# Will this change to a Trainium2 kernel pass its check?

The kernel runs 3 model parts in a row (eva02, sana, gemma270) on the 8 cores of one Trainium2 chip. It is written with Tile and Bass and kept as a source tree under src/, which a build step joins into one file. The check builds it, runs it in the instruction-level simulator with the race detector on, and compares the outputs with a reference. The source before the change passes.

## The change

~~~diff
--- a/src/common/arena.py
+++ b/src/common/arena.py
@@ -7,7 +7,7 @@
     "const": 10624,
     "ring": SLOT_BYTES * SLOTS,
     "early": 34816,
-    "mail": 15616,
+    "mail": 15680,
 }
 REGIONS["work"] = END - BASE - sum(REGIONS.values())
 def region_start(name):
--- a/src/common/exchange.py
+++ b/src/common/exchange.py
@@ -1,5 +1,5 @@
 from concourse.replica_groups import get_cc_xor_peer_info, get_hbm_peer
-from src.common.arena import WIDTH
+from src.common.arena import FP32, WIDTH
 ARMS, CORES = 128, 8
 ENGINES = 8
 def route_to_first(logical):
@@ -32,6 +32,9 @@
         m.nc.gpsimd.remote_dma_broadcast_einops(out, in_, remote_sem=there, local_sem=here, **pattern)
         self.sent[name] = (here, m.nc.gpsimd.remote_dma_broadcast_local_sem_inc, None)
         return (there, 16, None)
+    def hello(self):
+        out = self.box("hello", [128, 8, 2], FP32)
+        self.spread("hello", out, self.m.const["zero"][:, 0:2], [self.m.const["ones_at"]], repeat="R p c -> S p R c")
     def to_peer(self, name, out, in_, after):
         m, g = self.m, self.m.nc.gpsimd
         there, here = self.semaphores(name)
--- a/src/eva02/attend.py
+++ b/src/eva02/attend.py
@@ -1,4 +1,5 @@
 from concourse import mybir
+from src.common import warm
 from src.eva02 import peaks
 OP = mybir.AluOpType
 ACT = mybir.ActivationFunctionType
@@ -58,10 +59,12 @@
 def run(m, L, cols, after_rows):
     for tile in range(8):
         peaks.find(m, L, 0, tile, 2 * (tile % 3))
+        warm.keep(m, 7, 1)
         if tile == 4:
             peaks.to_row(m, L, 0, 0, 6)
-    peaks.find(m, L, 1, 0, 4, False)
+    peaks.score(m, L, 1, 0, 4)
     peaks.to_row(m, L, 0, 1, 7)
+    peaks.reduce(m, L, 1, 0, 4, False)
     after_rows()
     scores(m, L, 0)
     scores(m, L, 1)
--- a/src/eva02/layer.py
+++ b/src/eva02/layer.py
@@ -15,7 +15,7 @@
         m.dve.mark(m.nc.vector.memset(L.zhT[0 : C.OLD, g, C.HID_KT - 1, :], 0.0))
 def begin(m, L):
     L.rstd_at, L.z_at, L.turned, L.hT_at = {}, {}, {}, {0: [], 1: []}
-    L.raw_at, L.products_at, L.turn_free, L.turns, L.arm_at, L.row_at, L.peak_at, L.mix_at = {}, {}, [None, None], 0, {}, {}, {}, {}
+    L.scored, L.raw_at, L.products_at, L.turn_free, L.turns, L.arm_at, L.row_at, L.peak_at, L.mix_at = {}, {}, {}, [None, None], 0, {}, {}, {}, {}
     L.p_at, L.p_free = [None] * 3, [None] * 3
 def projections(m, L, cols):
     act, dve = m.act, m.dve
--- a/src/eva02/peaks.py
+++ b/src/eva02/peaks.py
@@ -1,20 +1,24 @@
 from concourse import mybir
 OP = mybir.AluOpType
 ROW = (64, 0)
-def find(m, L, h, tile, pair, whole=True):
-    q, k, v = L.arm["q"], L.arm["k"], m.nc.vector
-    done = []
+def score(m, L, h, tile, pair):
+    q, k = L.arm["q"], L.arm["k"]
     for half in range(2):
         m.pe.wait(L.arm_at["q", tile // 4], L.arm_at["k", half])
         m.bank_wait(pair + half)
         rhs = k[:, h, half * 512 : half * 512 + 512]
-        done.append(m.pe.mark(m.nc.tensor.matmul(m.psum.bank(pair + half), q[:, h, tile * 128 : (tile + 1) * 128], rhs, start=True, stop=True)))
+        inst = m.nc.tensor.matmul(m.psum.bank(pair + half), q[:, h, tile * 128 : (tile + 1) * 128], rhs, start=True, stop=True)
+        L.scored[h, tile, half] = m.pe.mark(inst)
+def reduce(m, L, h, tile, pair, whole):
     for half in range(1 if whole else 2):
-        m.dve.wait(done[1] if whole else done[half])
+        m.dve.wait(L.scored[h, tile, 1 if whole else half])
         src = m.psum.banks(pair, 2).rearrange("p a b -> p (a b)") if whole else m.psum.bank(pair + half)
-        mark = m.dve.mark(v.tensor_reduce(L.peak[:, h, tile, half : half + 1], src, mybir.AxisListType.X, OP.max))
+        mark = m.dve.mark(m.nc.vector.tensor_reduce(L.peak[:, h, tile, half : half + 1], src, mybir.AxisListType.X, OP.max))
         m.bank_free(mark, *((pair, pair + 1) if whole else (pair + half,)))
     L.peak_at[h, tile] = mark
+def find(m, L, h, tile, pair, whole=True):
+    score(m, L, h, tile, pair)
+    reduce(m, L, h, tile, pair, whole)
 def to_row(m, L, h, half, bank):
     tiles = range(half * 4, half * 4 + 4)
     four = slice(half * 4, half * 4 + 4)
--- a/src/eva02/project.py
+++ b/src/eva02/project.py
@@ -26,7 +26,7 @@
         L.mo.piece(half, L.x1[:, cols], done)
         warm.keep(m, 7, 4, marks[half], done)
     L.mo.close(C.EPS)
-    warm.keep(m, 7, 4, L.mo.joined)
+    warm.keep(m, 7, 2, L.mo.joined)
 def turn_own(m, L, cols):
     m.act.wait(cols.ready)
     m.dve.wait(cols.ready)
--- a/src/sana/layer.py
+++ b/src/sana/layer.py
@@ -3,16 +3,18 @@
 def run(m, L, cols, rows, meanwhile):
     L.m1.close(C.EPS)
     warm.keep(m, 7, 4)
-    warm.keep(m, 7, 4, L.m1.joined)
+    warm.keep(m, 7, 2, L.m1.joined)
     norm_in.turned(m, L, cols)
     m.dve.mark(m.nc.vector.memset(L.part, 0.0))
     qkv.keys(m, L, rows)
     qkv.values(m, L, rows)
     qkv.state(m, L)
     got = mix.trade(m, L)
-    qkv.queries(m, L, cols)
+    qkv.queries(m, L, cols, meanwhile)
     mix.total(m, L, got)
-    meanwhile()
+    meanwhile(3)
+    warm.keep(m, 7, 4)
+    warm.keep(m, 7, 8, got)
     mix.shares(m, L)
     ffn.clear_old(m, L)
     project.project(m, L, rows)
--- a/src/sana/mix.py
+++ b/src/sana/mix.py
@@ -21,20 +21,17 @@
             rows, at = slice(32 * j, 32 * j + 32), slice(g * C.WITH_SUM, (g + 1) * C.WITH_SUM)
             inst[j] = t.matmul(m.psum.bank(j)[:, at], L.qT[rows, g, :], L.state[rows, at], start=True, stop=True)
     done = [m.pe.mark(i) for i in inst]
-    sums = [m.psum.bank(j, C.STATE).rearrange("p (g e) -> p g e", e=C.WITH_SUM) for j in range(4)]
-    for j in range(4):
-        m.dve.wait(done[j])
-        mark = m.dve.mark(v.tensor_scalar(L.den[:, j, :], sums[j][:, :, C.HEAD], C.MIX_EPS, None, OP.add))
-    m.dve.wait(mark)
+    sums = m.psum.banks(0, 4)[:, :, 0 : C.STATE].rearrange("p j (g e) -> p j g e", e=C.WITH_SUM)
+    m.dve.wait(*done)
+    m.dve.wait(m.dve.mark(v.tensor_scalar(L.den, sums[:, :, :, C.HEAD], C.MIX_EPS, None, OP.add)))
     m.dve.wait(m.dve.mark(v.reciprocal(L.den, L.den)))
-    out = L.mix.rearrange("p (g j e) -> p g j e", j=4, e=C.HEAD)
-    for j in range(4):
-        over = L.den[:, j, :].unsqueeze(2).to_broadcast([128, C.GROUPS, C.HEAD])
-        mark = m.dve.mark(v.tensor_tensor(out[:, :, j, :], sums[j][:, :, 0 : C.HEAD], over, OP.mult))
-        m.bank_free(mark, j)
+    out = L.mix.rearrange("p (g j e) -> p j g e", j=4, e=C.HEAD)
     L.mixT_at = []
-    for bank, lane, ks in ((4, m.act, range(0, 5)), (5, m.dve, range(5, 9))):
-        done = turn.blocks(m, bank, [L.mix[:, k * 128 : (k + 1) * 128] for k in ks], [mark])
-        src = m.psum.half_words(bank, len(ks) * 128).rearrange("p (k t) -> p k t", t=128)
-        L.mixT_at.append(turn.out_plain(m, lane, L.mixT[:, ks[0] : ks[-1] + 1, :], src, bank, done))
+    for bank, lane, a, b in ((4, m.act, 0, 4), (5, m.dve, 4, 9)):
+        over = L.den[:, :, a:b].unsqueeze(3).to_broadcast([128, 4, b - a, C.HEAD])
+        mark = m.dve.mark(v.tensor_tensor(out[:, :, a:b, :], sums[:, :, a:b, 0 : C.HEAD], over, OP.mult))
+        turned = turn.blocks(m, bank, [L.mix[:, k * 128 : (k + 1) * 128] for k in range(a, b)], [mark])
+        src = m.psum.half_words(bank, (b - a) * 128).rearrange("p (k t) -> p k t", t=128)
+        L.mixT_at += [turn.out_plain(m, lane, L.mixT[:, a:b, :], src, bank, turned)] * (b - a)
+    m.bank_free(mark, 0, 1, 2, 3)
 
--- a/src/sana/project.py
+++ b/src/sana/project.py
@@ -8,7 +8,7 @@
     for c in range(C.CHUNKS):
         w = m.stream.use(f"s_o{c}")
         a, b = c * C.CHUNK, (c + 1) * C.CHUNK
-        done = dense.group(m, c, C.CHUNK, lambda k: L.mixT[:, k, :], lambda k: w[:, k, :], range(C.KT), rows.row("sana_b_o", a, b), lambda k: L.mixT_at)
+        done = dense.group(m, c, C.CHUNK, lambda k: L.mixT[:, k, :], lambda k: w[:, k, :], range(C.KT), rows.row("sana_b_o", a, b), lambda k: L.mixT_at[k])
         m.stream.done(f"s_o{c}", done)
         m.dve.wait(done)
         for lo, hi in ((a, min(b, C.Y_WIDTH)), (C.Y_WIDTH, b)):
@@ -19,7 +19,7 @@
         L.m2.piece(c, L.x1[:, a:b], mark)
     warm.keep(m, 7, 4, mark)
     L.m2.close(C.EPS)
-    warm.keep(m, 7, 4, L.m2.joined)
+    warm.keep(m, 7, 2, L.m2.joined)
 def turned(m, L, cols):
     m.act.wait(cols.ready)
     m.dve.wait(cols.ready)
--- a/src/sana/qkv.py
+++ b/src/sana/qkv.py
@@ -34,7 +34,7 @@
     m.dve.wait(m.pe.mark(inst))
     L.part_at = m.dve.mark(m.nc.vector.tensor_copy(L.part[:, 0 : C.STATE], m.psum.bank(6, C.STATE)))
     m.bank_free(L.part_at, 6)
-def queries(m, L, cols):
+def queries(m, L, cols, between):
     L.qT_at = []
     for c in range(C.CHUNKS):
         w = m.stream.use(f"s_q{c}")
@@ -46,4 +46,5 @@
             mark = m.act.mark(m.nc.scalar.activation(L.qT[:, c * 3 + t, :], src, ACT.Relu, bias=cols.col("sana_b_q", c * 3 + t), scale=1.0))
         m.bank_free(mark, c)
         L.qT_at.append(mark)
+        between(c)
 
--- a/src/schedule.py
+++ b/src/schedule.py
@@ -40,6 +40,7 @@
         tokens.load_trig(m, E)
         tokens.load_all(m, E)
         consts.build(m)
+        m.exchange.hello()
         for x in (cols, scols, gcols):
             x.clear()
         cols.load(m.act)
@@ -65,10 +66,11 @@
         there = [m.exchange.to_first("y0", y0_all, E.y, E.y_at)]
     with m.section("sana"):
         m.preload("Gelu_apprx_tanh")
-        def while_state_travels():
-            gemma_tables.build(m, G, gcols)
-            for i in range(len(cache.GROUPS)):
-                cache.turn_keys(m, G, i, 3 + i % 4, (m.act, m.dve)[i % 2])
+        def while_state_travels(i):
+            if i == 3:
+                return gemma_tables.build(m, G, gcols)
+            for n in range(3 * i, 3 * i + 3):
+                cache.turn_keys(m, G, n, 4 + n % 3, m.dve)
         sana.run(m, S, scols, rows, while_state_travels)
         m.stream.issue()
         m.exchange.await_at_first(there[0], y0_all)
~~~

## Review

The diff adds hello() to src/common/exchange.py, a broadcast into a new box, called in src/schedule.py before the column loads. This read of exchange.py is to show how box places memory, how spread builds its semaphores and what it waits on, and who must wait on a sent broadcast.

~~~text
$ cat -n src/common/exchange.py | sed -n '1,80p'
1	from concourse.replica_groups import get_cc_xor_peer_info, get_hbm_peer
2	from src.common.arena import WIDTH
3	ARMS, CORES = 128, 8
4	ENGINES = 8
5	def route_to_first(logical):
6	    peer = get_cc_xor_peer_info(logical, logical % CORES)
7	    mask, kept = peer.peer_dma_mask, 0
8	    for bit in range(16):
9	        if mask >> bit & 1 and kept.bit_count() < ENGINES:
10	            kept |= 1 << bit
11	    assert kept.bit_count() == ENGINES
12	    return peer.peer_pid, peer.peer_routing_id, kept
13	class Exchange:
14	    PAIR_ENGINES = 16
15	    def __init__(self, m):
16	        self.m = m
17	        self.at = 0
18	        self.sent = {}
19	    def box(self, name, shape, dtype):
20	        n = WIDTH[dtype]
21	        for d in shape[1:]:
22	            n *= d
23	        t = self.m.sbuf.place(name, shape, dtype, "mail", self.at)
24	        self.at += -(-n // 32) * 32
25	        return t
26	    def semaphores(self, name):
27	        return self.m.tc.alloc_semaphore(f"{name}_there"), self.m.tc.alloc_semaphore(f"{name}_here")
28	    def spread(self, name, out, in_, after, **pattern):
29	        m = self.m
30	        there, here = self.semaphores(name)
31	        m.pool.wait(*after)
32	        m.nc.gpsimd.remote_dma_broadcast_einops(out, in_, remote_sem=there, local_sem=here, **pattern)
33	        self.sent[name] = (here, m.nc.gpsimd.remote_dma_broadcast_local_sem_inc, None)
34	        return (there, 16, None)
35	    def to_peer(self, name, out, in_, after):
36	        m, g = self.m, self.m.nc.gpsimd
37	        there, here = self.semaphores(name)
38	        m.pool.wait(*after)
39	        for arm in g.switch_core_id(n=ARMS):
40	            peer = get_hbm_peer(arm.pa)
41	            assert peer.peer_dma_mask.bit_count() == self.PAIR_ENGINES
42	            g.remote_dma(out, in_, there, here, peer.peer_pid, peer.peer_routing_id, peer.peer_dma_mask)
43	        self.sent[name] = (here, self.PAIR_ENGINES, None)
44	        return (there, self.PAIR_ENGINES, None)
45	    def to_first(self, name, whole, in_, after):
46	        m, g = self.m, self.m.nc.gpsimd
47	        there, here = self.semaphores(name)
48	        m.pool.wait(*after)
49	        for arm in g.switch_core_id(n=ARMS):
50	            rank = arm.logical % CORES
51	            if rank:
52	                g.remote_dma(whole[rank * 128 : (rank + 1) * 128, :], in_, there, here, *route_to_first(arm.logical))
53	            else:
54	                g.sem_inc(here, ENGINES)
55	        self.sent[name] = (here, ENGINES, None)
56	        m.named.append(whole)
57	        return there
58	    def await_at_first(self, there, whole):
59	        m, s = self.m, self.m.nc.sync
60	        total = (CORES - 1) * ENGINES
61	        s.wait_ge(there, (s.partition_id() == 0) * total)
62	        s.clobber_nop([s.lower_ap(whole)])
63	        m.also[m.sp.mark(s.nop())] = [whole]
64	    def settle(self, *arrivals):
65	        self.m.pool.wait(*self.sent.values(), *arrivals)
~~~

Boxes lie one after another in the mail region from offset 0 (lines 19-25); spread waits on Pool for its after list and returns an arrival semaphore that hello discards; settle waits on the sent entries and the passed arrivals. Named in the diff, src/schedule.py is read to see what stands around hello, what settle is passed, and how the kernel ends.

~~~text
$ cat -n src/schedule.py | sed -n '22,101p'
22	def program(tc, ins, outs):
23	    nc = tc.nc
24	    y0_all = nc.dram_tensor("y0_all", [1024, 1024], outs[0].dtype)[:, :]
25	    y1_all = nc.dram_tensor("y1_all", [1024, 1152], outs[0].dtype)[:, :]
26	    m = Machine(tc, ins)
27	    m.stream, m.exchange = Stream(m), Exchange(m)
28	    m.stream.plan(eva_loads(ins) + sana_loads(ins) + gemma_loads(ins))
29	    E = EvaPlan(m)
30	    S = SanaPlan(m, E.y)
31	    G = GemmaPlan(m, S.y)
32	    shelf = Shelf(m.sbuf, "c", "const")
33	    consts.place(m, shelf)
34	    cols = consts.Columns(m, shelf, "e", EVA_COLS)
35	    scols = consts.Columns(m, shelf, "s", SANA_COLS)
36	    gcols = consts.Columns(m, shelf, "g", gemma_cols())
37	    rows = consts.Rows(m, shelf, 2496)
38	    with m.section("eva02"):
39	        consts.load(m, m.act)
40	        tokens.load_trig(m, E)
41	        tokens.load_all(m, E)
42	        consts.build(m)
43	        for x in (cols, scols, gcols):
44	            x.clear()
45	        cols.load(m.act)
46	        eva02.begin(m, E)
47	        eva02.fill(m, E)
48	        tokens.tables(m, E)
49	        cols.turn(3)
50	        eva02.projections(m, E, cols)
51	        attend.run(m, E, cols, rows.clear)
52	        m.preload("Silu")
53	        m.stream.issue(upto=m.stream.loads[14].name)
54	        load_cache(m, G, "k", E.early_free)
55	        tokens.load_own(m, E)
56	        rows.load(m.sp, ROWS)
57	        scols.load(m.sp)
58	        gcols.load(m.sp)
59	        project.trade(m, E)
60	        scols.turn(3)
61	        gcols.turn(4)
62	        eva02.rest(m, E, cols, rows, lambda half, mark: norm_in.moments(m, S, half, mark))
63	        load_cache(m, G, "v", [E.recv_at])
64	        m.stream.issue(upto="s_up0")
65	        there = [m.exchange.to_first("y0", y0_all, E.y, E.y_at)]
66	    with m.section("sana"):
67	        m.preload("Gelu_apprx_tanh")
68	        def while_state_travels():
69	            gemma_tables.build(m, G, gcols)
70	            for i in range(len(cache.GROUPS)):
71	                cache.turn_keys(m, G, i, 3 + i % 4, (m.act, m.dve)[i % 2])
72	        sana.run(m, S, scols, rows, while_state_travels)
73	        m.stream.issue()
74	        m.exchange.await_at_first(there[0], y0_all)
75	    store(nc, outs[0], y0_all, E.y)
76	    with m.section("gemma270_attention"):
77	        m.preload("Exp")
78	        there.append(m.exchange.to_first("y1", y1_all, S.y, [S.y_at]))
79	        gemma.attention(m, G, S.y_at)
80	        m.exchange.await_at_first(there[1], y1_all)
81	    store(nc, outs[1], y1_all, S.y)
82	    with m.section("gemma270_rest"):
83	        m.preload("Gelu_apprx_tanh")
84	        gemma.rest(m, G)
85	        m.exchange.settle()
86	    nc.sync.dma_start(out=outs[2][:, :], in_=G.rows[0:16, :])
~~~

settle at schedule.py line 85 gets no arrivals, so those lines wait only on the sent side of hello. Open hazards so far: the unwaited arrival, hello's source, the box end in mail, the smaller work region, and Pool order. Machine, built at line 26, is read for waits, marks, bank guards, sections and what is cleared.

~~~text
$ cat -n src/common/machine.py | sed -n '1,80p'
1	from contextlib import contextmanager
2	from concourse import mybir
3	from src.common import arena
4	class Lane:
5	    def __init__(self, tc, engine, name):
6	        self.e = engine
7	        self.sem = tc.alloc_semaphore(f"{name}_count")
8	        self.n, self.seen, self.section = 0, {}, None
9	    def enter(self, section):
10	        self.n, self.section = 0, section
11	        self.seen = {k: v for k, v in self.seen.items() if k[1] is None}
12	    def mark(self, inst):
13	        inst.then_inc(self.sem, 1)
14	        self.n += 1
15	        return (self.sem, self.n, self.section)
16	    @property
17	    def so_far(self):
18	        return (self.sem, self.n, self.section)
19	    def wait(self, *marks):
20	        for m in marks:
21	            if isinstance(m, list):
22	                self.wait(*m)
23	            elif m is not None and m[2] in (None, self.section):
24	                sem, value, section = m
25	                key = (id(sem), section)
26	                if self.seen.get(key, 0) < value:
27	                    self.e.wait_ge(sem, value)
28	                    self.seen[key] = value
29	class Batch:
30	    def __init__(self, tc, name):
31	        self.sem = tc.alloc_semaphore(name)
32	        self.n = 0
33	    def add(self, lane, out, in_):
34	        lane.e.dma_start(out=out, in_=in_).then_inc(self.sem, 16)
35	        self.n += 16
36	    @property
37	    def all(self):
38	        return (self.sem, self.n, None)
39	class Machine:
40	    def __init__(self, tc, ins):
41	        nc = tc.nc
42	        self.tc, self.nc, self.ins = tc, nc, ins
43	        self.pe = Lane(tc, nc.tensor, "pe")
44	        self.act = Lane(tc, nc.scalar, "act")
45	        self.dve = Lane(tc, nc.vector, "dve")
46	        self.pool = Lane(tc, nc.gpsimd, "pool")
47	        self.sp = Lane(tc, nc.sync, "sp")
48	        self.lanes = (self.pe, self.act, self.dve, self.pool, self.sp)
49	        self.sbuf = arena.Sbuf(nc)
50	        self.psum = arena.Psum(nc)
51	        self.const = {}
52	        self.stream = None
53	        self.exchange = None
54	    @contextmanager
55	    def section(self, name):
56	        done = {}
57	        for lane in self.lanes:
58	            lane.enter(name)
59	        self.psum.free = [None] * 8
60	        before = {i.name for i in self.nc.all_instructions()}
61	        with self.tc.tile_critical(name=name, done=done):
62	            self.also, self.named = {}, []
63	            yield self
64	            body = [i for i in self.nc.all_instructions() if i.name not in before]
65	            mine = [*self.sbuf.touched(body), self.psum.t[:], *self.named]
66	            for lane in self.lanes[:4]:
67	                if lane.n:
68	                    done[(lane.sem, lane.n)] = mine
69	            for (sem, value, _), tensors in self.also.items():
70	                done[(sem, value)] = tensors
71	    def preload(self, function):
72	        self.nc.scalar.preload_act_table(getattr(mybir.ActivationFunctionType, function))
73	    def bank_wait(self, bank):
74	        self.pe.wait(self.psum.free[bank])
75	    def bank_free(self, mark, *banks):
76	        for b in banks:
77	            self.psum.free[b] = mark
~~~

Machine's waits skip marks of other sections (line 23), and a section hands Tile the four engine counts (lines 66-68); hello's arrival is in neither. No semaphore clear shows there. The grep follows hello's operands zero and ones_at, and the tiles placed in each region, to show what ordered the source, who lies in mail, and what turn_keys may overlay.

~~~text
$ grep -rnE '\"zero\"|ones_at|\.box\(|place\(|\.spread\(|zeros? ?=|Shelf\(' src
src/sana/mix.py:6:    return m.exchange.spread("shares", L.shares, L.part, [L.part_at], rearrange="R p (S c) -> S p R c")
src/sana/mix.py:11:    L.state_at = m.exchange.spread("state", L.state, L.total, [m.dve.mark(inst)], repeat="R p c -> S p (R c)")
src/sana/plan.py:9:        w = Shelf(m.sbuf, "s", "work")
src/sana/plan.py:20:        w2 = Shelf(m.sbuf, "s", "work", mark)
src/sana/plan.py:25:        w3 = Shelf(m.sbuf, "s", "work", mark)
src/sana/plan.py:30:        self.hT_peer = m.exchange.box("s_hT_peer", [128, C.KT, 128], BF16)
src/sana/plan.py:31:        self.part_peer = m.exchange.box("s_part_peer", [128, C.D], BF16)
src/sana/plan.py:32:        self.shares = m.exchange.box("s_shares", [128, 8, C.SHARE], FP32)
src/sana/plan.py:33:        self.state = m.exchange.box("s_state", [128, 8 * C.SHARE], BF16)
src/sana/qkv.py:16:        mark = m.act.mark(m.nc.scalar.activation(L.k[:, c * C.CHUNK : (c + 1) * C.CHUNK], m.psum.bank(c, C.CHUNK), ACT.Relu, bias=m.const["zero"][:, 0:1]))
src/schedule.py:32:    shelf = Shelf(m.sbuf, "c", "const")
src/schedule.py:33:    consts.place(m, shelf)
src/common/norm.py:6:    m.pool.wait(m.dve.mark(m.nc.vector.tensor_scalar(out, var, eps, None, OP.add)), m.const["ones_at"])
src/common/arena.py:26:    def place(self, name, shape, dtype, region, offset):
src/common/arena.py:45:        t = self.sbuf.place(f"{self.prefix}_{name}", shape, dtype, self.region, self.at)
src/common/stream.py:11:        ring = m.sbuf.place("ring", [128, arena.SLOTS, arena.SLOT_BYTES // 2], BF16, "ring", 0)
src/common/consts.py:12:def place(m, shelf):
src/common/consts.py:18:    for name, n, dtype in (("ones", 128, BF16), ("ones32", 128, FP32), ("zero", 8, FP32), ("minus_half", 16, FP32), ("spare", 8, FP32)):
src/common/consts.py:30:    for name, value in (("ones", 1.0), ("ones32", 1.0), ("zero", 0.0), ("minus_half", -0.5)):
src/common/consts.py:31:        c["ones_at"] = m.pool.mark(nc.gpsimd.memset(c[name], value))
src/common/consts.py:32:    m.pool.wait(c["ones_at"])
src/common/exchange.py:23:        t = self.m.sbuf.place(name, shape, dtype, "mail", self.at)
src/gemma270/project.py:25:    L.all_at = m.exchange.spread(
src/gemma270/rms.py:9:    m.pe.wait(after, m.const["ones_at"])
src/gemma270/plan.py:9:        self.k = s.place("g_k", [128, C.SEQS, C.TILES, 2, 128], BF16, "early", 0)
src/gemma270/plan.py:10:        self.v = s.place("g_v", [128, C.SEQS, C.TILES, 2, 128], BF16, "early", 17408)
src/gemma270/plan.py:11:        w = Shelf(s, "g", "work", 35840)
src/gemma270/plan.py:43:        self.all = m.exchange.box("g_all", [128, 8, C.KT, 2], FP32)
src/gemma270/plan.py:44:        self.parts = m.exchange.box("g_parts", [128, 8, C.KT * C.TOKENS], FP32)
src/gemma270/ffn.py:31:    done = m.act.mark(m.nc.scalar.activation(flat, m.psum.bank(0, 2 * N), ACT.Gelu_apprx_tanh, bias=m.const["zero"][:, 0:1]))
src/gemma270/ffn.py:48:    got = m.exchange.spread("parts", L.parts, flat, [done], repeat="R p c -> S p R c")
src/gemma270/attend.py:20:    m.pe.wait(done, m.const["ones_at"])
src/gemma270/attend.py:54:    L.p_at = m.act.mark(m.nc.scalar.activation(L.p.rearrange(flat), L.s.rearrange(flat), ACT.Exp, bias=m.const["zero"][:, 0:1], scale=C.SCORE_SCALE))
src/build.py:20:    return SRC.parent / (module.replace(".", "/") + ".py")
src/build.py:47:        self.prefix = "" if name == "src.main" else name.removeprefix("src.").replace(".", "_") + "__"
src/build.py:181:    def place(name):
src/build.py:186:                place(x)
src/build.py:191:            place(name)
src/build.py:195:        where.append((len(out), name.replace(".", "/") + ".py"))
src/eva02/project.py:7:    L.recv_at = m.exchange.spread("mix", L.recv, L.mixT, L.mixT_at, rearrange="R p (S t) -> S p R t")
(52 lines in all)
~~~

zero is memset before ones_at's final value on Pool (consts.py 30-32), and Pool waits for that value at consts.py line 32, so hello's source is written before Pool reaches the broadcast. The wait on arrival stays the open question: this grep of lib/ for the broadcast, remote semaphores and end-of-kernel clears is to find which files decide whether an unawaited remote increment may be reported.

~~~text
$ grep -rnE 'remote_dma_broadcast|remote_sem|sem_clear|clear_sem|semaphore race|free_semaphore|release_semaphore|def alloc_semaphore' lib/concourse
(library or docs, not printed)
~~~

The grep pointed to lib/concourse/tile_rust.pyi lines 734-751 for semaphore allocation and freeing, and race_detector.pyi lines 165 and 210 for remote increments; whether an unawaited one is reported is not yet shown. The stub around 734 is read to learn whether hello's two semaphores are cleared at close, and what must hold then.

~~~text
$ cat -n lib/concourse/tile_rust.pyi | sed -n '724,765p'
(library or docs, not printed)
~~~

The earlier grep in lib/ also pointed to race_detector.pyi lines 165 and 210, whose names concern remote semaphores, and what the clear at close needs is still unread. This read is to show what the detector requires between a remote increment that no core waits for and a clear of the same semaphore at the end.

~~~text
$ cat -n lib/concourse/race_detector.pyi | sed -n '150,229p'
(library or docs, not printed)
~~~

The allocation stub says that a semaphore from alloc_semaphore is cleared and freed at the close of the context, unless a critical section has freed it before with free_semaphores; the race detector lines just read do not state the ordering rule. This grep of docs/ is to find what page states how a remote increment must be waited for before that clear.

~~~text
$ grep -rnE '(remote|arriv|peer|other core).*(clear|unwaited|barrier|in flight|never wait|not wait)|clear.*(remote|arriv|in flight|peer|other core)' docs
(library or docs, not printed)
~~~

The end-of-kernel clear rule was not stated by the lines found. hello is now the first remote transfer, so this grep over src/ is to show where a barrier stands and what follows settle.

~~~text
$ grep -rnE 'barrier|settle|replica|TileContext|exit|\.sent|collective|pool\.wait|clear_sem|turn_keys|len\(GROUPS|GROUPS =|CHUNKS =' src
src/sana/config.py:5:CHUNKS = D // CHUNK
src/sana/config.py:10:GROUPS = HEADS // 4
src/sana/plan.py:28:        self.sent = w3.put("sent", [128, C.D], BF16)
src/sana/ffn.py:46:        inst = (m.nc.scalar.copy if lane is m.act else m.nc.vector.tensor_copy)(L.sent[:, cols], m.psum.bank(base + c, C.CHUNK))
src/sana/ffn.py:49:    L.part_at = m.exchange.to_peer("s_part", L.part_peer, L.sent, sent)
src/schedule.py:71:                cache.turn_keys(m, G, i, 3 + i % 4, (m.act, m.dve)[i % 2])
src/schedule.py:85:        m.exchange.settle()
src/common/norm.py:6:    m.pool.wait(m.dve.mark(m.nc.vector.tensor_scalar(out, var, eps, None, OP.add)), m.const["ones_at"])
src/common/consts.py:32:    m.pool.wait(c["ones_at"])
src/common/exchange.py:1:from concourse.replica_groups import get_cc_xor_peer_info, get_hbm_peer
src/common/exchange.py:18:        self.sent = {}
src/common/exchange.py:31:        m.pool.wait(*after)
src/common/exchange.py:33:        self.sent[name] = (here, m.nc.gpsimd.remote_dma_broadcast_local_sem_inc, None)
src/common/exchange.py:38:        m.pool.wait(*after)
src/common/exchange.py:43:        self.sent[name] = (here, self.PAIR_ENGINES, None)
src/common/exchange.py:48:        m.pool.wait(*after)
src/common/exchange.py:55:        self.sent[name] = (here, ENGINES, None)
src/common/exchange.py:64:    def settle(self, *arrivals):
src/common/exchange.py:65:        self.m.pool.wait(*self.sent.values(), *arrivals)
src/gemma270/tables.py:5:    dve.wait(cols.ready, m.exchange.sent["mix"])
src/gemma270/rms.py:17:    m.pool.wait(mean)
src/gemma270/cache.py:3:GROUPS = [(b, t, min(t + 4, C.TILES)) for b in range(C.SEQS) for t in range(0, C.TILES, 4)]
src/gemma270/cache.py:4:def turn_keys(m, L, group, bank, lane):
src/build.py:53:                sys.exit(f"{path_of(name)}:{n.lineno}: import src modules at the top of the file, by full path")
src/build.py:59:                            sys.exit(f"{path_of(name)}:{n.lineno}: write 'import {a.name} as x'")
src/build.py:74:            sys.exit(f"{at}: {self.name} has no name {name}")
src/build.py:161:            sys.exit(f"no such module: {name}")
src/eva02/config.py:7:HID_CHUNKS = HID // CHUNK
src/eva02/layer.py:6:    pool.wait(pool.so_far)
src/eva02/layer.py:10:            pool.wait(pool.mark(g.memset(L.arm[n][other, h, :], value)))
~~~

src/ holds no line naming a barrier, and schedule.py line 85 is the caller of settle shown by that list, so hello_there has no wait in the diff or in those lines. The earlier grep pointed to 02-tile.md lines 174 and 436 for increments from other cores and the clear; what does the page require around the clear?

~~~text
$ cat -n docs/trainium-docs/programming-models/02-tile.md | sed -n '415,450p'
(library or docs, not printed)
~~~

Lines 415-450 concern loops and do not state the close rule for a foreign increment, so that question stays open against hello. turn_keys now runs among the queries: gemma270/plan.py line 11 begins a work shelf at 35840. Which Gemma tiles lie there?

~~~text
$ cat -n src/gemma270/plan.py | sed -n '1,48p'
1	from src.common.arena import BF16, FP32, Shelf
2	from src.common.machine import Batch
3	from src.common.stream import Load
4	from src.gemma270 import config as C
5	class Plan:
6	    def __init__(self, m, y1):
7	        self.y1 = y1
8	        s = m.sbuf
9	        self.k = s.place("g_k", [128, C.SEQS, C.TILES, 2, 128], BF16, "early", 0)
10	        self.v = s.place("g_v", [128, C.SEQS, C.TILES, 2, 128], BF16, "early", 17408)
11	        w = Shelf(s, "g", "work", 35840)
12	        self.one_plus = w.put("one_plus", [128, 20], FP32)
13	        self.gain = w.put("gain", [128, 5, 2], FP32)
14	        self.rot = w.put("rot", [128, 2, 5, 2], FP32)
15	        self.xT = w.put("xT", [128, C.KT, 2], FP32)
16	        self.sq = w.put("sq", [128, 80], FP32)
17	        self.rstd = w.put("rstd", [128, 5], FP32)
18	        self.diag = w.put("diag", [128, 6, 16], FP32)
19	        self.tmp = w.put("tmp", [128, 80], FP32)
20	        self.h = w.put("h", [128, C.KT, 2], BF16)
21	        self.qkv = w.put("qkv", [128, 12, 2], FP32)
22	        self.a = w.put("a", [128, 5, 2, 2], FP32)
23	        self.b = w.put("b", [128, 5, 2, 2], FP32)
24	        self.q16 = w.put("q16", [128, 2, 2, 4], BF16)
25	        self.k16 = w.put("k16", [128, 2, 2], BF16)
26	        self.prod = w.put("prod", [128, 2, 2, 4], FP32)
27	        self.s = w.put("s", [128, 2, C.TILES + 1, 4], FP32)
28	        self.p = w.put("p", [128, 2, C.TILES + 1, 4], BF16)
29	        self.peak = w.put("peak", [128, 8], FP32)
30	        self.top = w.put("top", [128, 8], FP32)
31	        self.sums = w.put("sums", [128, 8], FP32)
32	        self.fresh = w.put("fresh", [128, 2, 2, 4], FP32)
33	        self.mix = w.put("mix", [128, 8, 2], BF16)
34	        self.y = w.put("y", [128, C.KT, 2], FP32)
35	        self.xm = w.put("xm", [128, C.KT, 2], FP32)
36	        self.h2 = w.put("h2", [128, C.KT, C.TOKENS], BF16)
37	        self.gelu = w.put("gelu", [128, 2, C.TOKENS], FP32)
38	        self.hid = w.put("hid", [128, 2, C.TOKENS], BF16)
39	        self.part = w.put("part", [128, C.KT, C.TOKENS], FP32)
40	        self.fin = w.put("fin", [128, C.KT, C.TOKENS], FP32)
41	        self.out16 = w.put("out16", [128, C.KT, C.TOKENS], BF16)
42	        self.rows = w.put("rows", [128, C.D], BF16)
43	        self.all = m.exchange.box("g_all", [128, 8, C.KT, 2], FP32)
44	        self.parts = m.exchange.box("g_parts", [128, 8, C.KT * C.TOKENS], FP32)
45	def cols():
46	    n = lambda x: "gemma270_" + x
47	    return [(n("g_a"), 5), (n("g_a2"), 5), (n("g_m"), 5), (n("g_m2"), 5), (n("g_qn"), 2), (n("g_kn"), 2), (n("cos"), 1), (n("sin"), 1)]
48	def ktiles(w, a, b, rows=None):
~~~

The Gemma plan puts k and v in early (lines 9-10), one_plus to rows on the work shelf of line 11, and all and parts in mail boxes (lines 43-44); whether any of these share bytes with what the Sana queries or total still use is to be settled. The Sana plan's shelves were named by the earlier grep at lines 9, 20 and 25; where do its query tiles end?

~~~text
$ cat -n src/sana/plan.py | sed -n '1,42p'
1	from src.common.arena import BF16, FP32, Shelf, region_start
2	from src.common.stream import Load
3	from src.sana import config as C
4	Y0_AT = 27904
5	class Plan:
6	    def __init__(self, m, y0):
7	        self.y0 = y0
8	        assert y0.tensor.manual_sbuf_range[0] == region_start("work") + Y0_AT
9	        w = Shelf(m.sbuf, "s", "work")
10	        self.z = w.put("z", [128, C.D], BF16)
11	        self.hT = w.put("hT", [128, C.KT, 128], BF16)
12	        self.x1 = w.put("x1", [128, C.D], FP32)
13	        self.mix = w.put("mix", [128, C.D], BF16)
14	        self.mixT = w.put("mixT", [128, C.KT, 128], BF16)
15	        self.part = w.put("part", [128, 8 * C.SHARE], FP32)
16	        self.total = w.put("total", [128, C.SHARE], BF16)
17	        self.den = w.put("den", [128, 4, C.GROUPS], FP32)
18	        self.shelf = w
19	        mark = w.at + 1024
20	        w2 = Shelf(m.sbuf, "s", "work", mark)
21	        self.k = w2.put("k", [128, C.D], BF16)
22	        self.v = w2.put("v", [128, C.HEADS, C.WITH_SUM], BF16)
23	        self.qT = w2.put("qT", [128, C.KT, 128], BF16)
24	        assert w2.at <= Y0_AT, w2.at
25	        w3 = Shelf(m.sbuf, "s", "work", mark)
26	        self.hidT = w3.put("hidT", [128, 2, C.HID_KT, 128], BF16)
27	        self.y = w3.put("y", [128, C.D], BF16)
28	        self.sent = w3.put("sent", [128, C.D], BF16)
29	        assert w3.at <= Y0_AT, w3.at
30	        self.hT_peer = m.exchange.box("s_hT_peer", [128, C.KT, 128], BF16)
31	        self.part_peer = m.exchange.box("s_part_peer", [128, C.D], BF16)
32	        self.shares = m.exchange.box("s_shares", [128, 8, C.SHARE], FP32)
33	        self.state = m.exchange.box("s_state", [128, 8 * C.SHARE], BF16)
34	def ktiles(w, a, b):
35	    return w[:, a:b].rearrange("(k p) n -> p k n", p=128)
36	def loads(ins):
37	    w = {k: ins["sana_w_" + k] for k in ("q", "k", "v", "o", "mup", "mdown")}
38	    out = []
39	    for n in "kvqo":
40	        for c in range(C.CHUNKS):
41	            out.append(Load(f"s_{n}{c}", [(0, [128, C.KT, C.CHUNK], ktiles(w[n], c * C.CHUNK, (c + 1) * C.CHUNK))]))
42	    for c, (a, b) in enumerate(C.UP):
~~~

The Sana plan asserts its query tiles end by 27904 (lines 4, 24) and the Gemma shelf starts at 35840, so those Sana tiles and that shelf stay apart; turn_keys' own body was not opened. The hazard that weighs most is hello_there, which no printed line waits for. Does the changed kernel pass, or does the run report that semaphore?

## Verdict

1. The change adds an early broadcast hello, splits peaks.find, moves turn_keys among the queries, narrows mix waits to mixT_at[k] and changes warm counts.

2. Source: consts.py 30-31 write zero before the last ones_at mark, and Pool waits for it at line 32, so exchange.py 31 has nothing left to wait for (machine.py 26). Closed.

3. Box: exchange.py 23-24 give it the next mail bytes; 8*2*4 = 64 bytes match 15680 - 15616 in arena.py. Whether the smaller work region still fits was not read; open, light.

4. Overlap: Sana's shelves end by 27904 (sana/plan.py 4, 24, 29), Gemma's work shelf starts at 35840 and its k lies in early (gemma270/plan.py 9-11). The body of turn_keys, its banks against the queries, and dense.group were not read; open, light.

5. Mix: bank_free for banks 0-3 follows the last multiply in the diff, and each mixT_at entry names the copy of its own k. The rest of that order is likely sound.

6. Heaviest: spread returns the arrival semaphore (exchange.py 34), but hello drops it. settle waits on sent values, which hold the local semaphore (33, 65), and schedule.py 85 passes no arrival. A core thus does not know that the peers' increments of its hello_there landed. By tile_rust.pyi such a semaphore is cleared and freed at the close of the context, unless a critical section has freed it before with free_semaphores. Section counts (machine.py 66-68) cover engine marks alone. So foreign increments are likely unordered with that clear: a semaphore race. No line read states the detector's rule, so this is weighed, not proved.

Forecast: semaphore race.

## The check

~~~text
tile_stack_eva02_sana_gemma270.py: 42 modules, 1784 lines
E   concourse.bass_interp.WorkerRaceCondition: Worker process crashed during simulation: 1 (exit code 1), 3 (exit code 1), 4 (exit code 1), 5 (exit code 1), 6 (exit code 1), 7 (exit code 1), 8 (exit code 1)
E   Worker 1 raised bass_rust.SemaphoreRace: Pool (I-5458) clears semaphore 131:hello_there from 16 to 0 but is not ordered after these increments of it, which may then land after it:
E     core 0 (I-241) (incremented it to 2)
E     core 6 (I-241) (incremented it to 4)
E     core 4 (I-241) (incremented it to 6)
E     core 7 (I-241) (incremented it to 8)
E     core 5 (I-241) (incremented it to 10)
E     core 3 (I-241) (incremented it to 12)
E     core 1 (I-241) (incremented it to 14)
E     core 2 (I-241) (incremented it to 16)
E   (The other workers' errors are in this exception's `raised`, and on stderr.)
1 failed
~~~

## Finding the cause

The run answered the question: it does not pass, and Pool's clear of hello_there is unordered after the eight increments. The list of increments, from cores 0 to 7, reaches 16, the value of the arrival that spread returns. Does returning that arrival from hello and passing it to settle on Pool cure the race?

The message names Pool instruction I-5458, which clears hello_there (semaphore 131) from 16 to 0 without being ordered after the increments from cores 0 to 7, each of 2, so 8 * 2 = 16. In src/common/exchange.py the new hello calls spread, which returns (there, 16, None), and drops that value. settle then makes Pool wait on self.sent.values(), which for hello holds the local semaphore hello_here, and src/schedule.py calls settle without arrivals. A wait on hello_here tells a core nothing of the broadcasts that the other cores send to it. Pool therefore reaches the clear at the close with no wait on hello_there behind it. The line of the change that set this off is the self.spread call in hello, whose result is not kept.

~~~diff
--- a/src/common/exchange.py
+++ b/src/common/exchange.py
@@ -34,7 +34,7 @@
         return (there, 16, None)
     def hello(self):
         out = self.box("hello", [128, 8, 2], FP32)
-        self.spread("hello", out, self.m.const["zero"][:, 0:2], [self.m.const["ones_at"]], repeat="R p c -> S p R c")
+        return self.spread("hello", out, self.m.const["zero"][:, 0:2], [self.m.const["ones_at"]], repeat="R p c -> S p R c")
     def to_peer(self, name, out, in_, after):
         m, g = self.m, self.m.nc.gpsimd
         there, here = self.semaphores(name)
--- a/src/schedule.py
+++ b/src/schedule.py
@@ -40,7 +40,7 @@
         tokens.load_trig(m, E)
         tokens.load_all(m, E)
         consts.build(m)
-        m.exchange.hello()
+        greeted = m.exchange.hello()
         for x in (cols, scols, gcols):
             x.clear()
         cols.load(m.act)
@@ -84,6 +84,6 @@
     with m.section("gemma270_rest"):
         m.preload("Gelu_apprx_tanh")
         gemma.rest(m, G)
-        m.exchange.settle()
+        m.exchange.settle(greeted)
     nc.sync.dma_start(out=outs[2][:, :], in_=G.rows[0:16, :])
 
~~~

Pool waits for hello_there to reach 16 in settle, before the clear, so the reported semaphore race should be gone. The early broadcast, the split peaks and the moved key turns stay as they are. The check likely passes, though turn_keys and dense.group were not read.

~~~text
tile_stack_eva02_sana_gemma270.py: 42 modules, 1784 lines
Relative error of output 0 in the simulator: 4.702e-03
Relative error of output 1 in the simulator: 4.268e-03
Relative error of output 2 in the simulator: 9.070e-02
E   AssertionError: relative error 9.070423e-02 > 2e-2 in output 2
E   assert 0.09070423009335896 < 0.02
1 failed
~~~

The semaphore race is gone, so the wait on hello_there cured it; but output 2 now has relative error 9.07e-02, while outputs 0 and 1 stay under 5e-03. Output 2 is the Gemma rows, so the moved turn_keys is suspect. Which lines of src/gemma270 use the groups, tiles and sequences?

~~~text
$ grep -rnE 'GROUPS|TILES|SEQS|turn_keys' src/gemma270
src/gemma270/config.py:3:SEQS, CORES = 2, 8
src/gemma270/config.py:6:TILES = PAST // 128
src/gemma270/config.py:8:TOKENS = SEQS * CORES
src/gemma270/plan.py:9:        self.k = s.place("g_k", [128, C.SEQS, C.TILES, 2, 128], BF16, "early", 0)
src/gemma270/plan.py:10:        self.v = s.place("g_v", [128, C.SEQS, C.TILES, 2, 128], BF16, "early", 17408)
src/gemma270/plan.py:27:        self.s = w.put("s", [128, 2, C.TILES + 1, 4], FP32)
src/gemma270/plan.py:28:        self.p = w.put("p", [128, 2, C.TILES + 1, 4], BF16)
src/gemma270/plan.py:65:        for b in range(C.SEQS):
src/gemma270/cache.py:3:GROUPS = [(b, t, min(t + 4, C.TILES)) for b in range(C.SEQS) for t in range(0, C.TILES, 4)]
src/gemma270/cache.py:4:def turn_keys(m, L, group, bank, lane):
src/gemma270/cache.py:5:    b, t0, t1 = GROUPS[group]
src/gemma270/attend.py:5:T = C.TILES
src/gemma270/attend.py:10:    for b in range(C.SEQS):
src/gemma270/attend.py:17:    for b in range(C.SEQS):
~~~

The search above lists the lines in src/gemma270 that use GROUPS and turn_keys; the group list itself was shown earlier at src/gemma270/cache.py line 3. This read of cache.py is to show what turn_keys waits for, which bank and lane it uses, and what it writes for each group.

~~~text
$ cat -n src/gemma270/cache.py | sed -n '1,40p'
1	from src.common import turn
2	from src.gemma270 import config as C
3	GROUPS = [(b, t, min(t + 4, C.TILES)) for b in range(C.SEQS) for t in range(0, C.TILES, 4)]
4	def turn_keys(m, L, group, bank, lane):
5	    b, t0, t1 = GROUPS[group]
6	    sources = [L.k[:, b, t, f, :] for t in range(t0, t1) for f in range(2)]
7	    done = turn.blocks(m, bank, sources, [L.kv_at["k", b]])
8	    src = m.psum.half_words(bank, len(sources) * 128)
9	    dst = L.k[:, b, t0:t1, :, :].rearrange("p t f e -> p (t f e)")
10	    L.keys_at = getattr(L, "keys_at", []) + [turn.out_plain(m, lane, dst, src, bank, done)]
~~~

cache.py line 3 makes a short last group for each sequence, and the call in the change reaches three groups for each index; the number of groups still needs PAST, and the number of calls the Sana chunk count. This grep over src is to show those constants and where keys_at is waited for.

~~~text
$ grep -rnE 'PAST\b|^D, |^D =|CHUNK\b ?=|CHUNKS = |keys_at|between\(|meanwhile|while_state_travels|cache\.' src
src/sana/config.py:1:D, HID, HEADS, HEAD = 1152, 2880 // 2, 36, 32
src/sana/config.py:4:CHUNK = 384
src/sana/config.py:5:CHUNKS = D // CHUNK
src/sana/layer.py:3:def run(m, L, cols, rows, meanwhile):
src/sana/layer.py:13:    qkv.queries(m, L, cols, meanwhile)
src/sana/layer.py:15:    meanwhile(3)
src/sana/qkv.py:49:        between(c)
src/schedule.py:69:        def while_state_travels(i):
src/schedule.py:73:                cache.turn_keys(m, G, n, 4 + n % 3, m.dve)
src/schedule.py:74:        sana.run(m, S, scols, rows, while_state_travels)
src/gemma270/config.py:1:D, HEADS, HEAD, FFN_OWN = 640, 4, 256, 256
src/gemma270/config.py:2:PAST = 2176
src/gemma270/config.py:6:TILES = PAST // 128
src/gemma270/cache.py:10:    L.keys_at = getattr(L, "keys_at", []) + [turn.out_plain(m, lane, dst, src, bank, done)]
src/gemma270/attend.py:8:    m.pe.wait(L.q_at, *L.keys_at)
src/eva02/config.py:1:D, HIDDEN, HEADS, HEAD = 1024, 2688, 16, 64
src/eva02/config.py:6:CHUNK = 448
src/eva02/config.py:7:HID_CHUNKS = HID // CHUNK
src/eva02/ffn.py:44:        between(half)
~~~

The constants came out as PAST 2176 over 128, so 17 tiles, and 1152 over 384, so 3 chunks; cache.py line 3 then makes 5 groups for each of 2 sequences, 10 in all, and attend.py line 8 waits on the keys that were turned. Does letting the last chunk take the remaining group bring output 2 within the limit?

The message names output 2, the Gemma rows, with relative error 9.07e-02. src/gemma270/cache.py line 3 makes a group for t in range(0, 17, 4), so 5 groups for each sequence and 10 for 2 sequences; 17 is 2176 // 128 from config.py lines 2 and 6. src/sana/qkv.py line 49 calls between(c) once for each of 1152 // 384 = 3 chunks, and src/schedule.py turns three groups each time, range(3 * i, 3 * i + 3), so groups 0 to 8. Group 9, sequence 1 and tile 16, is never turned by that loop, where the old one ran over len(cache.GROUPS). L.keys_at lists the turned groups, so attend.py line 8 has nothing to wait for there, and the key tile stays unturned. The range of the change set this off.

~~~diff
--- a/src/schedule.py
+++ b/src/schedule.py
@@ -69,7 +69,7 @@
         def while_state_travels(i):
             if i == 3:
                 return gemma_tables.build(m, G, gcols)
-            for n in range(3 * i, 3 * i + 3):
+            for n in range(3 * i, len(cache.GROUPS) if i == 2 else 3 * i + 3):
                 cache.turn_keys(m, G, n, 4 + n % 3, m.dve)
         sana.run(m, S, scols, rows, while_state_travels)
         m.stream.issue()
~~~

The last chunk turns groups 6 to 9, the tenth on bank 4, so the last key tile of sequence 1 is turned before attention. Output 2 should fall under 2e-2, likely near the other outputs, and the check likely passes with no race.

~~~text
tile_stack_eva02_sana_gemma270.py: 42 modules, 1784 lines
Relative error of output 0 in the simulator: 4.702e-03
Relative error of output 1 in the simulator: 4.268e-03
Relative error of output 2 in the simulator: 5.590e-03
1 passed
~~~

The fix was run again with one part left out at a time (lines of the changed kernel):
- src/common/exchange.py:37: needed; without it: E   concourse.bass_interp.WorkerRaceCondition: Worker process crashed during simulation: 1 (exit code 1), 2 (exit code 1), 3 (exit code 1), 4 (exit code 1), 5 (exit code 1), 6 (exit code 1), 8 (exit c
- src/schedule.py:43: needed; without it: E   NameError: name 'greeted' is not defined
- src/schedule.py:72: needed; without it: E   AssertionError: relative error 9.070423e-02 > 2e-2 in output 2
- src/schedule.py:87: needed; without it: E   concourse.bass_interp.WorkerRaceCondition: Worker process crashed during simulation: 2 (exit code 1), 3 (exit code 1), 4 (exit code 1), 5 (exit code 1), 6 (exit code 1), 7 (exit code 1), 8 (exit c

## Why

The changed kernel failed first at Pool's clear of hello_there from 16 to 0, which was not ordered after the increments from cores 0 to 7. In src/common/exchange.py, hello dropped the arrival that spread returns, and for hello settle waited on hello_here. With the arrival passed to settle, the SemaphoreRace was gone.

Then output 2 had error 9.07e-02. The first try slipped in keeping range(3 * i, 3 * i + 3): three chunks turn key groups 0 to 8, while cache.py line 3 makes ten. Turning group 9 too gave 5.590e-03, and the check passed; without that line the error returned.

In these runs, hello_there's clear raced while its arrivals went unawaited and held once settle waited for them, and output 2 failed with nine key groups turned and held with all ten.

Read before the verdict: src/common/exchange.py:1-80, src/schedule.py:22-101, src/common/machine.py:1-80, lib/concourse/tile_rust.pyi:724-765, lib/concourse/race_detector.pyi:150-229, docs/trainium-docs/programming-models/02-tile.md:415-450, src/gemma270/plan.py:1-48, src/sana/plan.py:1-42.
